# Will this change to a Trainium2 kernel pass its check?

The kernel runs 3 model parts in a row (bitnet, griffin, tinyllama) on the 8 cores of one Trainium2 chip. It is written with Tile and Bass and kept as a source tree under src/, which a build step joins into one file. The check builds it, runs it in the instruction-level simulator with the race detector on, and compares the outputs with a reference. The source before the change passes.

## The change

~~~diff
--- a/src/bitnet/attend.py
+++ b/src/bitnet/attend.py
@@ -13,7 +13,7 @@
         for b in range(2):
             one = both[:, h, b, :]
             nc.gpsimd.affine_select(one, one, [[-1, T]], ALU.is_ge, MASKED, base=HALF_T * h + 80 * b, channel_multiplier=1)
-    nc.gpsimd.tensor_copy(ar.sb("b_maskx")[:], both[:, bass.ds(k.core.half, 1), :, :].squeeze(1))
+    nc.gpsimd.tensor_copy(ar.sb("b_maskx")[:], both[:, bass.ds(k.core(nc.gpsimd).half, 1), :, :].squeeze(1))
 class Unit:
     def __init__(self, k, n, q, kT, v, mask, out):
         self.k, self.n, self.q, self.kT, self.v, self.mask, self.out = k, n, q, kT, v, mask, out
--- a/src/bitnet/blocks.py
+++ b/src/bitnet/blocks.py
@@ -5,7 +5,7 @@
     full = [[(2 * r + j, every[:, r, PARTS[j]]) for r in range(8)] for j in range(2)]
     return full + [[(16 + j, every[:, j::4, PARTS[2]]) for j in range(4)]]
 def mine(k, ps):
-    return ps[:, bass.ds(k.core.half * HALF_T, HALF_T)]
+    return ps[:, bass.ds(k.core(k.nc.vector).half * HALF_T, HALF_T)]
 def parts(own):
     return [own[:, p] for p in PARTS]
 def three_blocks(sums, parts_of, leave):
--- a/src/bitnet/load.py
+++ b/src/bitnet/load.py
@@ -3,10 +3,10 @@
 from src.common.dims import CORES, P, blocks
 def chunks(w, cols):
     return w[:, cols].rearrange("(k p) n -> p k n", p=P)
-def own(core):
-    return bass.ds(core.id * 256, 256)
-def extra(core):
-    return bass.ds(core.quad * P + 2048, P)
+def own(k):
+    return bass.ds(k.core(k.nc.sync).id * 256, 256)
+def extra(k):
+    return bass.ds(k.core(k.nc.sync).quad * P + 2048, P)
 def inputs(k):
     x = k.ins["bitnet_x"]
     k.cols.add("b_ga", k.ins["bitnet_g_a"].rearrange("(k p) -> k p", p=P))
@@ -20,27 +20,27 @@
         pieces += [(rope[:, i, :2, :], k.ins[name][:256].rearrange("(b p) n -> p b n", p=P)), (rope[:64, i, 2, :], k.ins[name][256:T])]
     k.stream.load(rope, pieces, "small")
 def residual(k):
-    ar, core, x = k.ar, k.core, k.ins["bitnet_x"]
+    ar, core, x = k.ar, k.core(k.nc.sync), k.ins["bitnet_x"]
     a, b, e = ar.sb("b_xown"), ar.sb("b_xownb"), ar.sb("b_xext")
-    k.stream.load(a, [(a[:], x[:256, own(core)].rearrange("(b p) n -> p b n", p=P))])
-    k.stream.load(b, [(b[:], x[256:T, own(core)])])
-    rows = x[bass.ds(core.half * HALF_T, HALF_T), extra(core)]
+    k.stream.load(a, [(a[:], x[:256, own(k)].rearrange("(b p) n -> p b n", p=P))])
+    k.stream.load(b, [(b[:], x[256:T, own(k)])])
+    rows = x[bass.ds(core.half * HALF_T, HALF_T), extra(k)]
     k.stream.load(e, [(e[:], rows.rearrange("(b p) n -> p b n", p=80))])
 def gains(k):
     gm = k.ins["bitnet_g_m"].rearrange("(k p) -> k p", p=P)
-    k.cols.add("b_gm", gm[bass.ds(k.core.id * 2, 2), :])
-    k.cols.add("b_gm", gm[bass.ds(k.core.quad + 16, 1), :])
+    k.cols.add("b_gm", gm[bass.ds(k.core(k.nc.sync).id * 2, 2), :])
+    k.cols.add("b_gm", gm[bass.ds(k.core(k.nc.sync).quad + 16, 1), :])
     k.cols.load("rows1", k.nc.sync)
 def kv(k):
     t = k.ar.sb("b_wkv")
     k.stream.load(t, [(t[:, :, s], chunks(k.ins[f"bitnet_w_{n}"], slice(0, KV_OWN))) for s, n in enumerate("kv")])
 def queries(k):
     w = k.ins["bitnet_w_q"]
-    for name, cols in (("b_wq", own(k.core)), ("b_wqx", extra(k.core))):
+    for name, cols in (("b_wq", own(k)), ("b_wqx", extra(k))):
         k.stream.load(k.ar.sb(name), [(k.ar.sb(name)[:], chunks(w, cols))])
-def out(k):
-    for name, cols in (("b_wo", own(k.core)), ("b_wox", extra(k.core))):
-        k.stream.load(k.ar.sb(name), [(k.ar.sb(name)[:], chunks(k.ins["bitnet_w_o"], cols))])
+def out(k, after=None):
+    for name, cols in (("b_wo", own(k)), ("b_wox", extra(k))):
+        k.stream.load(k.ar.sb(name), [(k.ar.sb(name)[:], chunks(k.ins["bitnet_w_o"], cols))], after=after)
 def up(k, part):
     t = k.ar.sb(f"b_wgu{part}")
     pieces = []
@@ -57,9 +57,9 @@
     k.stream.load(t, [(t[:, r], body[:, r, :, cols]) for r in range(CORES)], after=after)
     k.stream.load(u, [(u[:], tail[:, :, cols])], after=after)
 def down(k):
-    down_part(k, "b_wd", "b_wdt", own(k.core), None)
+    down_part(k, "b_wd", "b_wdt", own(k), None)
 def down_extra(k, after=None):
-    down_part(k, "b_wdx", "b_wdtx", extra(k.core), after)
+    down_part(k, "b_wdx", "b_wdtx", extra(k), after)
 def clear(k):
     nc, ar = k.nc, k.ar
     nc.gpsimd.memset(ar.sb("b_rope")[64:, :, 2, :], 0.0)
--- a/src/bitnet/norm_in.py
+++ b/src/bitnet/norm_in.py
@@ -1,5 +1,4 @@
 from src.bitnet.config import CHUNKS, D, EPS, SCALE, T
-from src.common.consts import warm
 from src.common.dims import ACT, ALU, BF, P, blocks
 from src.common.matmul import Turns
 from src.common.norms import columns_to_rows, rsqrt_mean
@@ -7,14 +6,12 @@
     return k.ar.sb(("b_x0", "b_x1", "b_x2r")[b])
 def turn_x(k):
     nc, ar = k.nc, k.ar
-    idle = warm(nc, ar, 7, 1)
     for c in range(CHUNKS):
         ps = ar.bank(c % 4, (P, T), k.f32)
         for b, (a, m) in enumerate(blocks(T)):
             nc.tensor.matmul(ps[:, a : a + m], x_rows(k, b)[:, c * P : c * P + P], ar.sb("ident")[:m, :m], start=True, stop=True)
-        warm(nc, ar, 7, 1, 256, idle)
         gain = k.cols.col("b_ga", c)
-        if c % 5 in (1, 3):
+        if c % 9 in (1, 3, 5, 7):
             nc.scalar.activation(ar.sb("b_xT")[:, c, :], ps[:], ACT.Copy, scale=gain)
         else:
             nc.vector.tensor_scalar(ar.sb("b_xT")[:, c, :], ps[:], gain, None, ALU.mult)
--- a/src/bitnet/qkv.py
+++ b/src/bitnet/qkv.py
@@ -14,11 +14,12 @@
 def pick(k):
     nc, ar = k.nc, k.ar
     got = k.ex.view("ex_b", 6 * KV_OWN).rearrange("p r (b s n) -> p b r s n", b=3, s=2)
-    for s, (row, name, copy) in enumerate((("b_kall", "b_krow", nc.vector.tensor_copy), ("b_vall", "b_v", nc.scalar.copy))):
+    for s, (row, name, engine) in enumerate((("b_kall", "b_krow", nc.vector), ("b_vall", "b_v", nc.scalar))):
         every, t = ar.sb(row), ar.sb(name)
+        copy = nc.scalar.copy if s else nc.vector.tensor_copy
         for b in range(3):
             copy(every[:, b].rearrange("p (r n) -> p r n", r=8), got[:, b, :, s, :])
-        copy(t[:, :, 0, :], every[:, :, bass.ds(k.core.pair * P, P)])
+        copy(t[:, :, 0, :], every[:, :, bass.ds(k.core(engine).pair * P, P)])
         copy(t[:, :, 1, :], every[:, :, 512:640])
 def turn_keys(k):
     nc, ar = k.nc, k.ar
@@ -51,10 +52,10 @@
     def piece(c):
         def go():
             s.add([(w[:, i, :], ar.sb("b_xT")[:, i, :]) for i in range(c, c + 4)])
-            if c + 4 == CHUNKS:
-                rotate(k, ar.sb("b_qT")[:, j, :], ps, ar.sb("b_cosq"), ar.sb("b_sinq"))
-                if j == 2:
-                    k.nc.vector.tensor_copy(ar.sb("b_qx")[:], mine(k, ar.sb("b_qT")[:, 2, :]))
         return go
-    return [piece(c) for c in range(0, CHUNKS, 4)]
+    def leave():
+        rotate(k, ar.sb("b_qT")[:, j, :], ps, ar.sb("b_cosq"), ar.sb("b_sinq"))
+        if j == 2:
+            k.nc.vector.tensor_copy(ar.sb("b_qx")[:], mine(k, ar.sb("b_qT")[:, 2, :]))
+    return [piece(c) for c in range(0, CHUNKS, 4)] + [lambda: None] * (j == 2) + [leave]
 
--- a/src/bitnet/up.py
+++ b/src/bitnet/up.py
@@ -46,7 +46,7 @@
     for part in acts:
         tail.add([(k.ar.sb("b_wgut")[:, c, :], a) for c, a in part])
     square_relu(k, ar.sb("b_hidt")[:], ps[:FF_TAIL], ps[64 : 64 + FF_TAIL], FF_TAIL)
-    k.ex.gather(k.ex.view("ex_t", T, rows=FF_TAIL), ar.sb("b_hidt")[:])
+    k.marks["hid"] = k.ex.gather(k.ex.view("ex_t", T, rows=FF_TAIL), ar.sb("b_hidt")[:])
 def leave(k, j, ps, landing):
     hid = k.ar.sb("b_hid")[:, j, :]
     square_relu(k, hid, ps[0][:], ps[1][:], P)
--- a/src/common/kit.py
+++ b/src/common/kit.py
@@ -4,8 +4,8 @@
 from src.common.rank0 import RowSink
 from src.common.stream import Stream
 class Core:
-    def __init__(self, nc):
-        self.id = nc.partition_id()
+    def __init__(self, value):
+        self.id = value
         self.pair = self.id // 2
         self.odd = self.id % 2
         self.quad = self.id % 4
@@ -13,13 +13,16 @@
 class Kit:
     def __init__(self, tc, stack, ins, outs, arena):
         self.tc, self.nc, self.ins, self.outs, self.ar = tc, tc.nc, ins, outs, arena
-        self.f32, self.core = F32, None
+        self.f32, self.cores = F32, {}
         self.ex = Exchange(tc, stack, arena)
         self.stream = Stream(tc)
         self.cols = Columns(tc.nc, arena)
         self.marks = {}
         self.sinks = [RowSink(self, f"rows{i}", out.shape) for i, out in enumerate(outs[:2])]
         self.ex.open()
-    def read_index(self):
-        self.core = Core(self.nc)
+    def read_index(self, *engines):
+        core = Core(self.nc.partition_id([e.engine for e in engines]))
+        self.cores.update({e.engine: core for e in engines})
+    def core(self, engine):
+        return self.cores[engine.engine]
 
--- a/src/common/rank0.py
+++ b/src/common/rank0.py
@@ -25,7 +25,7 @@
     def store(self, out):
         k, to = self.k, self.places[0]
         total = self.sent * sum(_mask(self.places[r], to).bit_count() for r in range(CORES))
-        with k.tc.If(k.core.id < 1):
+        with k.tc.If(k.core(k.nc.sync).id < 1):
             k.ex.cc.wait_inc(self.sem, total, acquire=[self.rows[:, :]])
             k.nc.sync.dma_start(out=out[:, :], in_=self.rows[:, :])
 
--- a/src/griffin/gates.py
+++ b/src/griffin/gates.py
@@ -17,12 +17,12 @@
 def gates(k, j, t, r, i):
     nc, ar, c = k.nc, k.ar, k.ar.sb("g_col")
     tr, ti, keep, left, iu = (t[:, n, :] for n in range(5))
-    f, f2 = c[:, 4 + j : 5 + j], c[:, 6 + j : 7 + j]
+    f = c[:, 4 + j : 5 + j]
     nc.scalar.activation(tr, r[:], ACT.Tanh, bias=c[:, j : j + 1], scale=0.5)
-    nc.scalar.activation(left, tr, ACT.Exp, bias=f2, scale=f2)
+    nc.scalar.activation(keep, tr, ACT.Exp, bias=f, scale=f)
     nc.scalar.activation(ti, i[:], ACT.Tanh, bias=c[:, 2 + j : 3 + j], scale=0.5)
-    nc.scalar.activation(keep, tr, ACT.Exp, bias=f, scale=f)
-    nc.vector.tensor_scalar(left, left, 1.0, -1.0, ALU.min, ALU.mult)
+    nc.vector.tensor_scalar(keep, keep, 1.0, None, ALU.min)
+    nc.vector.scalar_tensor_tensor(left, keep, -1.0, keep, ALU.mult, ALU.mult)
     nc.vector.scalar_tensor_tensor(iu, ti, 1.0, ar.sb("g_u")[:, j, :], ALU.add, ALU.mult)
 def scan(k, j, t):
     nc, ar, at = k.nc, k.ar, slice(j * T, j * T + T)
--- a/src/griffin/rates.py
+++ b/src/griffin/rates.py
@@ -10,5 +10,4 @@
     nc.scalar.activation(soft, e, ACT.Ln, bias=1.0)
     nc.vector.scalar_tensor_tensor(soft, rate, 0.0, soft, ALU.max, ALU.add)
     nc.vector.tensor_scalar(c[:, 4:6], soft, -0.5 * RATE, None, ALU.mult)
-    nc.vector.tensor_scalar(c[:, 6:8], soft, -RATE, None, ALU.mult)
 
--- a/src/schedule.py
+++ b/src/schedule.py
@@ -14,19 +14,19 @@
 from src.tinyllama import out as t_out
 from src.tinyllama import qkv as t_qkv
 def start(k):
-    k.nc.scalar.preload_act_table(ACT.Exp)
+    nc = k.nc
+    for engine in (nc.vector, nc.scalar):
+        k.read_index(engine)
+    nc.scalar.preload_act_table(ACT.Exp)
+    consts.make(nc, k.ar)
     load.clear(k)
-    consts.make(k.nc, k.ar)
     load.inputs(k)
-    k.read_index()
-    consts.warm(k.nc, k.ar, 7, 18)
+    k.read_index(nc.sync, nc.gpsimd)
+    consts.warm(nc, k.ar, 7, 16)
     load.kv(k)
     load.queries(k)
     load.residual(k)
     load.gains(k)
-    load.out(k)
-    for part in range(3):
-        load.up(k, part)
     attend.masks(k)
 def later_columns(k):
     g_load.columns(k)
@@ -44,6 +44,9 @@
     norm_in.turn_x(k)
     norm_in.stats(k)
     qkv.kv(k)
+    load.out(k, k.marks["kv"])
+    for part in range(3):
+        load.up(k, part)
     load.down(k)
     norm_in.rope_tables(k)
     weave = Weave()
@@ -62,10 +65,10 @@
     up.pack_tails(k)
     consts.warm(k.nc, k.ar, 4, 6)
     for t, name in (("g_wu", "w_u"), ("g_wy", "w_y"), ("g_wr", "w_r"), ("g_wi", "w_i")):
-        g_load.weight(k, t, name)
+        g_load.weight(k, t, name, k.marks["x2"])
     up.run(k)
     for t, name in (("g_wo", "w_o"), ("g_wg", "w_mgate"), ("g_wm", "w_mup")):
-        g_load.weight(k, t, name)
+        g_load.weight(k, t, name, k.marks["hid"])
     k.cols.turn("rows", 5)
     tables_of_all(k)
     down.run(k, enter.ready)
@@ -73,8 +76,9 @@
 def griffin(k):
     proj.run(k)
     consts.warm(k.nc, k.ar, 4, 10)
-    g_load.weight(k, "g_wd", "w_mdown", k.marks["y0"])
+    g_load.weight(k, "g_wd", "w_mdown", k.marks["u"])
     gates.run(k)
+    consts.warm(k.nc, k.ar, 4, 8)
     t_load.cache(k, "t_k", "tinyllama_k_past")
     down.rows(k)
     down.send(k)
--- a/src/tinyllama/enter.py
+++ b/src/tinyllama/enter.py
@@ -14,7 +14,7 @@
         k.ex.stack(ar.sb("ex_p1")[:, :B], ar.sb("t_part")[:])
 def mine(k):
     nc, ar = k.nc, k.ar
-    at = bass.ds(k.core.odd * NB, NB)
+    at = bass.ds(k.core(nc.vector).odd * NB, NB)
     every = k.ex.view("ex_b", 2 * B).rearrange("p r (j b) -> p (r j) b", j=2)
     nc.vector.tensor_copy(ar.sb("t_x")[:], every[:, :, at])
     nc.vector.tensor_copy(ar.sb("t_mine")[:], ar.sb("ex_p1")[:, at])
~~~

## Review

The change moves weight loads behind marks, splits the index read per engine, drops a warm tile in turn_x and reuses keep for left in gates. Which order of calls does src/schedule.py hold, and which marks exist around the moved loads?

~~~text
$ cat -n src/schedule.py | sed -n '1,80p'
1	from src.bitnet import attend, down, load, norm_in, out, qkv, up
2	from src.common import consts
3	from src.common.dims import ACT
4	from src.common.weave import Weave
5	from src.griffin import down as g_down
6	from src.griffin import enter, gates, proj, rates
7	from src.griffin import load as g_load
8	from src.griffin import out as g_out
9	from src.griffin import up as g_up
10	from src.tinyllama import attend as t_attend
11	from src.tinyllama import cache, tables
12	from src.tinyllama import enter as t_enter
13	from src.tinyllama import load as t_load
14	from src.tinyllama import out as t_out
15	from src.tinyllama import qkv as t_qkv
16	def start(k):
17	    k.nc.scalar.preload_act_table(ACT.Exp)
18	    load.clear(k)
19	    consts.make(k.nc, k.ar)
20	    load.inputs(k)
21	    k.read_index()
22	    consts.warm(k.nc, k.ar, 7, 18)
23	    load.kv(k)
24	    load.queries(k)
25	    load.residual(k)
26	    load.gains(k)
27	    load.out(k)
28	    for part in range(3):
29	        load.up(k, part)
30	    attend.masks(k)
31	def later_columns(k):
32	    g_load.columns(k)
33	    t_load.columns(k)
34	    k.cols.load("rows", k.nc.gpsimd)
35	def tables_of_all(k):
36	    rates.columns(k)
37	    proj.zero_pad(k)
38	    tables.rotation(k)
39	    tables.masks(k)
40	    tables.zero_queries(k)
41	def bitnet(k):
42	    start(k)
43	    k.cols.turn("rows0", 7)
44	    norm_in.turn_x(k)
45	    norm_in.stats(k)
46	    qkv.kv(k)
47	    load.down(k)
48	    norm_in.rope_tables(k)
49	    weave = Weave()
50	    weave.add(qkv.queries(k, 0) + qkv.queries(k, 1))
51	    weave.rest()
52	    norm_in.residual(k)
53	    weave.add(qkv.queries(k, 2))
54	    qkv.pick(k)
55	    weave.fill(2)
56	    qkv.turn_keys(k)
57	    k.cols.turn("rows1", 1)
58	    attend.run(k, weave)
59	    load.down_extra(k)
60	    out.run(k)
61	    later_columns(k)
62	    up.pack_tails(k)
63	    consts.warm(k.nc, k.ar, 4, 6)
64	    for t, name in (("g_wu", "w_u"), ("g_wy", "w_y"), ("g_wr", "w_r"), ("g_wi", "w_i")):
65	        g_load.weight(k, t, name)
66	    up.run(k)
67	    for t, name in (("g_wo", "w_o"), ("g_wg", "w_mgate"), ("g_wm", "w_mup")):
68	        g_load.weight(k, t, name)
69	    k.cols.turn("rows", 5)
70	    tables_of_all(k)
71	    down.run(k, enter.ready)
72	    k.nc.scalar.preload_act_table(ACT.Gelu_apprx_tanh)
73	def griffin(k):
74	    proj.run(k)
75	    consts.warm(k.nc, k.ar, 4, 10)
76	    g_load.weight(k, "g_wd", "w_mdown", k.marks["y0"])
77	    gates.run(k)
78	    t_load.cache(k, "t_k", "tinyllama_k_past")
79	    down.rows(k)
80	    down.send(k)
~~~

src/schedule.py shows the order: load.out and load.up leave start and follow qkv.kv, and marks kv, x2, hid and u become needed. Where in src are marks, core, after and warm used?

~~~text
$ grep -rnE 'marks|\.core|after|warm\(|read_index|g_col"|weave\.' src
src/griffin/gates.py:18:    nc, ar, c = k.nc, k.ar, k.ar.sb("g_col")
src/griffin/gates.py:33:    k.marks["g"] = k.ex.gather(k.ex.view("ex_a", OWN)[:, :, at], ar.sb("g_mix")[:, at])
src/griffin/proj.py:48:    k.marks["u"] = k.ex.gather(k.ex.view("ex_b", OWN, 4096)[:, :, at], ar.sb("g_ub")[:, at])
src/griffin/rates.py:4:    nc, c = k.nc, k.ar.sb("g_col")
src/griffin/plan.py:14:    Item("g_col", (P, 32), F32, B_DOWN, G_DOWN),
src/griffin/enter.py:11:    k.marks["y0"] = k.ex.gather(k.ex.view("ex_b", OWN)[:, :, at], ar.sb("g_xg")[:, at])
src/griffin/enter.py:17:    norms.rstd_sum(k.nc, k.ar, k.ar.sb("ex_p1")[:, :T], k.ar.sb("g_col")[:, 16:18], T, D, EPS, 5)
src/griffin/enter.py:19:    norms.rstd_spread(k.nc, k.ar, k.ar.sb("g_rstd"), k.ar.sb("g_col")[:, 16:18], T, 5)
src/griffin/up.py:28:    k.marks["hid"] = k.ex.gather(k.ex.view("ex_a", FF_BLOCKS * T)[:, :, j * T : (j + 1) * T], ar.sb("g_hid")[:, j, :])
src/griffin/load.py:4:def weight(k, t, name, after=None):
src/griffin/load.py:7:    k.stream.load(t, [(t[:], w)], after=after)
src/griffin/out.py:14:        k.marks["x2b"] = k.ex.gather(landing[:, :, at], ar.sb("g_x2g")[:, at])
src/griffin/out.py:20:    norms.rstd_sum(k.nc, k.ar, k.ar.sb("ex_p0")[:, :T], k.ar.sb("g_col")[:, 18:20], T, D, EPS, 5)
src/griffin/out.py:22:    norms.rstd_spread(k.nc, k.ar, k.ar.sb("g_rstd"), k.ar.sb("g_col")[:, 18:20], T, 5)
src/schedule.py:21:    k.read_index()
src/schedule.py:22:    consts.warm(k.nc, k.ar, 7, 18)
src/schedule.py:50:    weave.add(qkv.queries(k, 0) + qkv.queries(k, 1))
src/schedule.py:51:    weave.rest()
src/schedule.py:53:    weave.add(qkv.queries(k, 2))
src/schedule.py:55:    weave.fill(2)
src/schedule.py:63:    consts.warm(k.nc, k.ar, 4, 6)
src/schedule.py:75:    consts.warm(k.nc, k.ar, 4, 10)
src/schedule.py:76:    g_load.weight(k, "g_wd", "w_mdown", k.marks["y0"])
src/schedule.py:82:    t_load.weights(k, k.marks["x2b"])
src/common/rank0.py:28:        with k.tc.If(k.core.id < 1):
src/common/kit.py:16:        self.f32, self.core = F32, None
src/common/kit.py:20:        self.marks = {}
src/common/kit.py:23:    def read_index(self):
src/common/kit.py:24:        self.core = Core(self.nc)
src/common/stream.py:8:    def load(self, tile, pieces, queue="big", after=None):
src/common/stream.py:16:        if after is not None:
src/common/stream.py:17:            wait_for(self.tc, section, after, "the exchange goes first")
src/common/consts.py:17:def warm(nc, ar, bank, n, width=512, ps=None):
src/common/exchange.py:21:    def send(self, every, mine, pattern, after=None):
src/common/exchange.py:24:        if after is not None:
src/common/exchange.py:25:            wait_for(self.tc, self.cc.last_trigger, after, "the landing bytes are free")
src/common/exchange.py:29:    def gather(self, every, mine, after=None):
src/common/exchange.py:30:        return self.send(every, mine, "R p f -> S p R f", after)
src/common/exchange.py:31:    def stack(self, every, mine, after=None):
src/common/exchange.py:32:        return self.send(every, mine, "R p f -> S (R p) f", after)
(67 lines in all)
~~~

src/common/exchange.py and src/common/stream.py hold waits. How does an exchange trigger, and what does its send return?

~~~text
$ cat -n src/common/exchange.py | sed -n '1,32p'
1	from src.common.arena import Item
2	from src.common.dims import BF, CORES, F32, GROUPS, P
3	from src.common.order import wait_for
4	from src.common.stages import LAST, LOAD
5	SENDS = 40
6	BUFFERS = {"ex_a": (P, 9216, BF), "ex_b": (P, 9216, BF), "ex_t": (48, 2560, BF), "ex_p0": (CORES, 320, F32), "ex_p1": (CORES, 320, F32)}
7	ITEMS = [Item(n, (p, c), t, LOAD, LAST) for n, (p, c, t) in BUFFERS.items()]
8	class Exchange:
9	    def __init__(self, tc, stack, arena):
10	        self.tc, self.scope, self.ar = tc, stack, arena
11	        self.bufs = [arena.sb(n)[:] for n in BUFFERS]
12	    def claim(self, buf):
13	        self.bufs.append(buf)
14	    def open(self):
15	        self.cc = self.scope.enter_context(self.tc.collective(replica_groups=GROUPS, shared_outs=self.bufs, sems=SENDS))
16	        self.free = list(self.cc.sems)
17	    def view(self, name, width, at=0, rows=None):
18	        buf = self.ar.sb(name)
19	        n = buf.shape[0] if rows is None else rows
20	        return buf[:n, at : at + CORES * width].rearrange("p (r f) -> p r f", r=CORES)
21	    def send(self, every, mine, pattern, after=None):
22	        sem = self.free.pop(0)
23	        inc = self.cc.remote_dma_broadcast_einops(every, mine, remote_sem=sem, repeat=pattern)
24	        if after is not None:
25	            wait_for(self.tc, self.cc.last_trigger, after, "the landing bytes are free")
26	        sent = self.cc.last_trigger
27	        self.cc.wait_inc(sem, inc, acquire=[every])
28	        return sent
29	    def gather(self, every, mine, after=None):
30	        return self.send(every, mine, "R p f -> S p R f", after)
31	    def stack(self, every, mine, after=None):
32	        return self.send(every, mine, "R p f -> S (R p) f", after)
~~~

A mark is the last trigger of an exchange. How does the stream load place its wait, and on which queue?

~~~text
$ cat -n src/common/stream.py | sed -n '1,17p'
1	from src.common.order import wait_for
2	RING = {"big": 6, "small": 12}
3	class Stream:
4	    def __init__(self, tc):
5	        self.tc = tc
6	        self.sems = {q: [tc.alloc_semaphore(f"{q}{i}", fresh=True) for i in range(n)] for q, n in RING.items()}
7	        self.turn = dict.fromkeys(RING, 0)
8	    def load(self, tile, pieces, queue="big", after=None):
9	        nc = self.tc.nc
10	        engine = nc.sync if queue == "big" else nc.scalar
11	        sem = self.sems[queue][self.turn[queue] % RING[queue]]
12	        self.turn[queue] += 1
13	        with self.tc.tile_critical(done={(sem, 16 * len(pieces)): [tile[:]]}) as section:
14	            for out, in_ in pieces:
15	                engine.dma_start(out=out, in_=in_).then_inc(sem, 16)
16	        if after is not None:
17	            wait_for(self.tc, section, after, "the exchange goes first")
~~~

Hazards named: a queue cycle on sync through late loads and index reads; a register per engine; gates precision or a column f2. Which engines touch q, k, v in src/bitnet/qkv.py?

~~~text
$ cat -n src/bitnet/qkv.py | sed -n '1,59p'
1	from concourse import bass
2	from src.bitnet.blocks import mine
3	from src.bitnet.config import CHUNKS, KV_OWN, T
4	from src.common.dims import ALU, BF, P, blocks
5	from src.common.matmul import Sum, accumulate
6	def kv(k):
7	    nc, ar = k.nc, k.ar
8	    w, own = ar.sb("b_wkv"), ar.sb("b_kvrow")
9	    for b, (a, m) in enumerate(blocks(T)):
10	        ps = ar.bank((6, 5, 0)[b], (P, 2 * KV_OWN), k.f32)
11	        accumulate(nc, ps[:m], [(ar.sb("b_xT")[:, c, a : a + m], w[:, c].rearrange("p s n -> p (s n)")) for c in range(CHUNKS)])
12	        nc.vector.tensor_scalar(own[:m, b, :], ps[:m], ar.sb("b_stat")[:m, 3 + b : 4 + b], None, ALU.mult)
13	    k.marks["kv"] = k.ex.gather(k.ex.view("ex_b", 6 * KV_OWN), own[:].rearrange("p b n -> p (b n)"))
14	def pick(k):
15	    nc, ar = k.nc, k.ar
16	    got = k.ex.view("ex_b", 6 * KV_OWN).rearrange("p r (b s n) -> p b r s n", b=3, s=2)
17	    for s, (row, name, copy) in enumerate((("b_kall", "b_krow", nc.vector.tensor_copy), ("b_vall", "b_v", nc.scalar.copy))):
18	        every, t = ar.sb(row), ar.sb(name)
19	        for b in range(3):
20	            copy(every[:, b].rearrange("p (r n) -> p r n", r=8), got[:, b, :, s, :])
21	        copy(t[:, :, 0, :], every[:, :, bass.ds(k.core.pair * P, P)])
22	        copy(t[:, :, 1, :], every[:, :, 512:640])
23	def turn_keys(k):
24	    nc, ar = k.nc, k.ar
25	    row, out, tmp = (ar.sb(n) for n in ("b_krow", "b_krot", "b_ktmp"))
26	    lo, hi = row[:, :, :, :64], row[:, :, :, 64:]
27	    cos, sin = (ar.sb("b_rope")[:, i].unsqueeze(2).broadcast_to([P, 3, 2, 64]) for i in range(2))
28	    nc.vector.tensor_tensor(tmp[:, 0], hi, sin, ALU.mult)
29	    nc.vector.tensor_tensor(tmp[:, 1], lo, cos, ALU.mult)
30	    nc.vector.tensor_tensor(out[:, :, :, :64], tmp[:, 1], tmp[:, 0], ALU.subtract)
31	    nc.vector.tensor_tensor(tmp[:, 2], lo, sin, ALU.mult)
32	    nc.vector.tensor_tensor(tmp[:, 3], hi, cos, ALU.mult)
33	    nc.vector.tensor_tensor(out[:, :, :, 64:], tmp[:, 3], tmp[:, 2], ALU.add)
34	    for g in range(2):
35	        ps = ar.bank(2 + g, (P, T), BF)
36	        for b, (a, m) in enumerate(blocks(T)):
37	            nc.tensor.transpose(ps[:, a : a + m], out[:m, b, g, :], ar.sb("ident")[:m, :m])
38	        nc.scalar.copy(ar.sb("b_kT")[:, g, :], ps[:])
39	def rotate(k, out, ps, cos, sin):
40	    nc, ar = k.nc, k.ar
41	    a, b = ar.next("b_turn"), ar.next("b_turn")
42	    nc.vector.tensor_tensor(a[:], ps[:], cos[:], ALU.mult)
43	    nc.vector.tensor_tensor(b[:64], ps[64:], sin[64:], ALU.mult)
44	    nc.vector.tensor_tensor(b[64:], ps[:64], sin[:64], ALU.mult)
45	    nc.vector.tensor_tensor(out, a[:], b[:], ALU.add)
46	def queries(k, j):
47	    ar = k.ar
48	    ps = ar.bank((6, 7, 5)[j], (P, T), k.f32)
49	    s = Sum(k.nc, ps[:], CHUNKS)
50	    w = ar.sb("b_wqx") if j == 2 else ar.sb("b_wq")[:, :, j * P : j * P + P]
51	    def piece(c):
52	        def go():
53	            s.add([(w[:, i, :], ar.sb("b_xT")[:, i, :]) for i in range(c, c + 4)])
54	            if c + 4 == CHUNKS:
55	                rotate(k, ar.sb("b_qT")[:, j, :], ps, ar.sb("b_cosq"), ar.sb("b_sinq"))
56	                if j == 2:
57	                    k.nc.vector.tensor_copy(ar.sb("b_qx")[:], mine(k, ar.sb("b_qT")[:, 2, :]))
58	        return go
59	    return [piece(c) for c in range(0, CHUNKS, 4)]
~~~

The weave moves leave to a later piece. In which order does src/bitnet/attend.py read b_qT and b_qx against weave.fill, and which banks does it claim?

~~~text
$ cat -n src/bitnet/attend.py | sed -n '1,78p'
1	from concourse import bass
2	from src.bitnet.blocks import PARTS
3	from src.bitnet.config import HALF_T, OWN, T
4	from src.common.consts import MASKED
5	from src.common.dims import ACT, ALU, AXIS_X, BF, P, blocks
6	from src.common.matmul import accumulate
7	from src.common.weave import in_steps
8	def masks(k):
9	    nc, ar = k.nc, k.ar
10	    both = ar.sb("b_masks")
11	    nc.gpsimd.memset(both[:], 0.0)
12	    for h in range(2):
13	        for b in range(2):
14	            one = both[:, h, b, :]
15	            nc.gpsimd.affine_select(one, one, [[-1, T]], ALU.is_ge, MASKED, base=HALF_T * h + 80 * b, channel_multiplier=1)
16	    nc.gpsimd.tensor_copy(ar.sb("b_maskx")[:], both[:, bass.ds(k.core.half, 1), :, :].squeeze(1))
17	class Unit:
18	    def __init__(self, k, n, q, kT, v, mask, out):
19	        self.k, self.n, self.q, self.kT, self.v, self.mask, self.out = k, n, q, kT, v, mask, out
20	        self.m, self.keys = q.shape[1], kT.shape[1]
21	    def score(self):
22	        k, m, keys = self.k, self.m, self.keys
23	        nc, ar = k.nc, k.ar
24	        at, rows = self.mask
25	        self.s = ar.bank(self.n % 2, (P, T), k.f32)
26	        nc.tensor.matmul(self.s[:m, :keys], self.q, self.kT, start=True, stop=False)
27	        nc.tensor.matmul(self.s[:m, at : at + rows.shape[1]], ar.sb("ident")[:m, :m], rows, start=False, stop=True)
28	    def soft(self):
29	        k, m, keys = self.k, self.m, self.keys
30	        nc, ar = k.nc, k.ar
31	        self.st, self.e = ar.next("b_soft"), ar.next("b_p")
32	        nc.vector.reduce_max(self.st[:m, 0:1], self.s[:m, :keys], AXIS_X, negate=True)
33	        bias, total = self.st[:m, 0:1], self.st[:m, 1:2]
34	        nc.scalar.activation(self.e[:m, :keys], self.s[:m, :keys], ACT.Exp, bias=bias, accum_out=total)
35	    def turn(self):
36	        k, m, keys = self.k, self.m, self.keys
37	        nc, ar = k.nc, k.ar
38	        p = ar.next("b_p")
39	        nc.vector.reciprocal(self.st[:m, 2:3], self.st[:m, 1:2])
40	        nc.vector.tensor_scalar(p[:m, :keys], self.e[:m, :keys], self.st[:m, 2:3], None, ALU.mult)
41	        self.pT, ps = ar.next("b_pT"), ar.bank(2 + self.n % 2, (P, 3, P), BF)
42	        parts = blocks(keys)
43	        for c, (a, w) in enumerate(parts):
44	            nc.tensor.transpose(ps[:w, c, :m], p[:m, a : a + w], ar.sb("ident")[:m, :m])
45	        full = sum(w == P for _, w in parts)
46	        copy = nc.vector.tensor_copy if self.n % 2 else nc.scalar.copy
47	        copy(self.pT[:, :full, :m], ps[:, :full, :m])
48	        if full < len(parts):
49	            w = parts[-1][1]
50	            copy(self.pT[:w, full, :m], ps[:w, full, :m])
51	    def mix(self):
52	        k, m = self.k, self.m
53	        mix = k.ar.bank(4, (P, P), k.f32)
54	        accumulate(k.nc, mix[:, :m], [(self.v[:w, c, :], self.pT[:w, c, :m]) for c, (_, w) in enumerate(blocks(self.keys))])
55	        k.nc.scalar.copy(self.out, mix[:, :m])
56	def units(k):
57	    ar, out = k.ar, []
58	    for j in range(2):
59	        for a, m in blocks(T):
60	            q, to = ar.sb("b_qT")[:, j, a : a + m], ar.sb("b_mix")[:, j * T + a : j * T + a + m]
61	            mask = (a, ar.sb("tri")[:m, :m])
62	            out.append(Unit(k, len(out), q, ar.sb("b_kT")[:, 0, : a + m], ar.sb("b_v")[:, :, 0, :], mask, to))
63	    for b in range(2):
64	        at = slice(80 * b, 80 * b + 80)
65	        q, to = ar.sb("b_qx")[:, at], ar.sb("b_mix")[:, PARTS[2]][:, at]
66	        out.append(Unit(k, len(out), q, ar.sb("b_kT")[:, 1, :], ar.sb("b_v")[:, :, 1, :], (0, ar.sb("b_maskx")[:, b, :]), to))
67	    return out
68	def run(k, weave):
69	    us = units(k)
70	    def mix(i):
71	        us[i].mix()
72	        if i in (2, 5, 7):
73	            j = (2, 5, 7).index(i)
74	            k.marks["mix"] = k.ex.gather(k.ex.view("ex_a", OWN)[:, :, PARTS[j]], k.ar.sb("b_mix")[:, PARTS[j]])
75	    def score(i):
76	        us[i].score()
77	        weave.fill()
78	    in_steps([score, lambda i: us[i].soft(), lambda i: us[i].turn(), mix], len(us))
~~~

How many steps does weave.fill take at each call, and does anything drain the list at the end?

~~~text
$ cat -n src/common/weave.py | sed -n '1,16p'
1	class Weave:
2	    def __init__(self):
3	        self.todo = []
4	    def add(self, pieces):
5	        self.todo += pieces
6	    def fill(self, n=1):
7	        for piece in self.todo[:n]:
8	            piece()
9	        self.todo = self.todo[n:]
10	    def rest(self):
11	        self.fill(len(self.todo))
12	def in_steps(steps, n):
13	    for t in range(n + len(steps) - 1):
14	        for s, step in enumerate(steps):
15	            if 0 <= t - s < n:
16	                step(t - s)
~~~

The weave has 7 pieces against 2 plus 8 fills, so leave runs at score 4, before score 6 reads b_qx. What do gates.py lines outside the change do with keep, left and tr?

~~~text
$ cat -n src/griffin/gates.py | sed -n '1,33p'
1	from src.common.dims import ACT, ALU
2	from src.griffin.config import OWN, T
3	from src.griffin.proj import project
4	def run(k):
5	    ar, got = k.ar, {}
6	    tiles = [ar.next("g_gate") for _ in range(2)]
7	    def leave(i, ps):
8	        got[i] = ps
9	        if i % 2:
10	            gates(k, i // 2, tiles[i // 2], got[i - 1], ps)
11	    blocks = [(ar.sb(w), j) for j in range(2) for w in ("g_wr", "g_wi")]
12	    project(k, (0, 1, 6, 7), k.ex.view("ex_b", OWN, 4096), blocks, leave)
13	    for j in range(2):
14	        k.nc.scalar.activation(tiles[j][:, 3, :], tiles[j][:, 3, :], ACT.Sqrt, bias=1.0)
15	        scan(k, j, tiles[j])
16	    k.nc.scalar.preload_act_table(ACT.Gelu_apprx_tanh)
17	def gates(k, j, t, r, i):
18	    nc, ar, c = k.nc, k.ar, k.ar.sb("g_col")
19	    tr, ti, keep, left, iu = (t[:, n, :] for n in range(5))
20	    f, f2 = c[:, 4 + j : 5 + j], c[:, 6 + j : 7 + j]
21	    nc.scalar.activation(tr, r[:], ACT.Tanh, bias=c[:, j : j + 1], scale=0.5)
22	    nc.scalar.activation(left, tr, ACT.Exp, bias=f2, scale=f2)
23	    nc.scalar.activation(ti, i[:], ACT.Tanh, bias=c[:, 2 + j : 3 + j], scale=0.5)
24	    nc.scalar.activation(keep, tr, ACT.Exp, bias=f, scale=f)
25	    nc.vector.tensor_scalar(left, left, 1.0, -1.0, ALU.min, ALU.mult)
26	    nc.vector.scalar_tensor_tensor(iu, ti, 1.0, ar.sb("g_u")[:, j, :], ALU.add, ALU.mult)
27	def scan(k, j, t):
28	    nc, ar, at = k.nc, k.ar, slice(j * T, j * T + T)
29	    keep, left, iu, feed, trail = (t[:, n, :] for n in range(2, 7))
30	    nc.vector.scalar_tensor_tensor(feed, iu, 0.5, left, ALU.mult, ALU.mult)
31	    nc.vector.tensor_tensor_scan(trail, keep, feed, 0.0, ALU.mult, ALU.add)
32	    nc.vector.tensor_tensor(ar.sb("g_mix")[:, at], trail, ar.sb("g_side")[:, j, :], ALU.mult)
33	    k.marks["g"] = k.ex.gather(k.ex.view("ex_a", OWN)[:, :, at], ar.sb("g_mix")[:, at])
~~~

Open: the partition read now covers vector, scalar, sync and gpsimd. What do the sinks of src/common/rank0.py emit, and which engine works inside the If?

~~~text
$ cat -n src/common/rank0.py | sed -n '1,30p'
1	from concourse import mybir
2	from concourse.libnrt import PhysicalAddress, fabric_of
3	from src.common.dims import BF, CORES
4	NODE = 128
5	FABRIC = fabric_of("TRN2")
6	def _places():
7	    return {pa.to_logical(): pa for pa in map(PhysicalAddress.from_phys, range(NODE))}
8	def _mask(a, b):
9	    return FABRIC.reachable_engines(a.rid, a.se_id, b.rid, b.se_id)
10	class RowSink:
11	    def __init__(self, k, name, shape):
12	        self.k, self.places, self.sent = k, _places(), 0
13	        self.rows = k.nc.dram_tensor(name, list(shape), BF)
14	        k.ex.claim(self.rows[:, :])
15	    def send(self, pieces):
16	        self.sem = self.k.ex.free.pop(0)
17	        tc, cc = self.k.tc, self.k.ex.cc
18	        for arm in tc.SwitchCoreId([mybir.EngineType.Pool], n=NODE):
19	            rank = arm.logical % CORES
20	            to = self.places[arm.logical - rank]
21	            todo = pieces(rank, self.rows)
22	            for out, in_ in todo:
23	                cc.remote_dma(out, in_, remote_sem=self.sem, pid=to.pnc, routing_id=to.rid, dma_engine_mask=_mask(arm.pa, to))
24	        self.sent = len(todo)
25	    def store(self, out):
26	        k, to = self.k, self.places[0]
27	        total = self.sent * sum(_mask(self.places[r], to).bit_count() for r in range(CORES))
28	        with k.tc.If(k.core.id < 1):
29	            k.ex.cc.wait_inc(self.sem, total, acquire=[self.rows[:, :]])
30	            k.nc.sync.dma_start(out=out[:, :], in_=self.rows[:, :])
~~~

rank0.py puts a collective wait and a sync copy in the If. Does the hid mark in src/bitnet/up.py come from an exchange issued before the loads that wait on it, and does its work depend on a later sync load?

~~~text
$ cat -n src/bitnet/up.py | sed -n '1,53p'
1	from src.bitnet.blocks import moving
2	from src.bitnet.out import rstd_spread, rstd_sum
3	from src.bitnet.config import CHUNKS, FF_BLOCKS, FF_OWN, FF_TAIL, OWN, T
4	from src.common.dims import ACT, ALU, P
5	from src.common.matmul import Sum
6	def square_relu(k, out, gate, up, rows):
7	    nc, ar = k.nc, k.ar
8	    t = ar.next("b_act")
9	    a, b, c = (t[:rows, i, :] for i in range(3))
10	    rstd = ar.sb("b_rstd2")
11	    first = up.start_partition()
12	    nc.vector.scalar_tensor_tensor(a, gate, 0.0, rstd[:rows, :], ALU.max, ALU.mult)
13	    nc.vector.tensor_tensor(b, up, rstd[first : first + rows, :], ALU.mult)
14	    nc.scalar.activation(c, a, ACT.Square)
15	    nc.gpsimd.tensor_tensor(out, c, b, ALU.mult)
16	def weight(k, c, at):
17	    t = k.ar.sb(f"b_wgu{c % 2}")[:, c // 2] if c < 16 else k.ar.sb("b_wgu2")[:, c - 16]
18	    return t[:, at : at + P]
19	def pack_tails(k):
20	    t, first = k.ar.sb("b_wgut"), FF_BLOCKS * P
21	    k.nc.gpsimd.memset(t[:], 0.0)
22	    for part, chunks in enumerate((slice(0, 16, 2), slice(1, 16, 2), slice(16, 20))):
23	        for i in range(2):
24	            src = k.ar.sb(f"b_wgu{part}")[:, :, i * FF_OWN + first : (i + 1) * FF_OWN]
25	            k.nc.gpsimd.tensor_copy(t[:, chunks, 64 * i : 64 * i + FF_TAIL], src)
26	def run(k):
27	    ar, held = k.ar, None
28	    acts = moving(k.ex.view("ex_b", OWN))
29	    landing = k.ex.view("ex_a", FF_BLOCKS * T)
30	    for j in range(FF_BLOCKS):
31	        ps = [ar.bank((0, 1, 2, 3)[2 * (j % 2) + i], (P, T), k.f32) for i in range(2)]
32	        sums = [Sum(k.nc, p[:], CHUNKS) for p in ps]
33	        for n, part in enumerate(acts):
34	            for i in range(2):
35	                sums[i].add([(weight(k, c, i * FF_OWN + j * P), a) for c, a in part])
36	            if (j, n) == (1, 0):
37	                rstd_spread(k)
38	                leave(k, 0, held, landing)
39	        if j == 0:
40	            rstd_sum(k)
41	            held = ps
42	        else:
43	            leave(k, j, ps, landing)
44	    ps = ar.bank(5, (P, T), k.f32)
45	    tail = Sum(k.nc, ps[:], CHUNKS)
46	    for part in acts:
47	        tail.add([(k.ar.sb("b_wgut")[:, c, :], a) for c, a in part])
48	    square_relu(k, ar.sb("b_hidt")[:], ps[:FF_TAIL], ps[64 : 64 + FF_TAIL], FF_TAIL)
49	    k.ex.gather(k.ex.view("ex_t", T, rows=FF_TAIL), ar.sb("b_hidt")[:])
50	def leave(k, j, ps, landing):
51	    hid = k.ar.sb("b_hid")[:, j, :]
52	    square_relu(k, hid, ps[0][:], ps[1][:], P)
53	    k.ex.gather(landing[:, :, j * T : (j + 1) * T], hid)
~~~

The hid mark's gather follows tail matmuls on b_wgut, packed from b_wgu parts that precede the marked loads. Which callers use mine or another core value, and on which engine do they consume it?

~~~text
$ grep -rnE 'mine\(|[^_]core\b|bass\.ds' src
src/schedule.py:92:    t_enter.mine(k)
src/common/rank0.py:28:        with k.tc.If(k.core.id < 1):
src/common/kit.py:16:        self.f32, self.core = F32, None
src/common/kit.py:24:        self.core = Core(self.nc)
src/tinyllama/enter.py:15:def mine(k):
src/tinyllama/enter.py:17:    at = bass.ds(k.core.odd * NB, NB)
src/bitnet/down.py:15:        nc.vector.tensor_tensor(y[j], ps[j][:] if j < 2 else mine(k, ps[j]), x2[j], ALU.add)
src/bitnet/attend.py:16:    nc.gpsimd.tensor_copy(ar.sb("b_maskx")[:], both[:, bass.ds(k.core.half, 1), :, :].squeeze(1))
src/bitnet/attend.py:21:    def score(self):
src/bitnet/attend.py:75:    def score(i):
src/bitnet/attend.py:76:        us[i].score()
src/bitnet/attend.py:78:    in_steps([score, lambda i: us[i].soft(), lambda i: us[i].turn(), mix], len(us))
src/bitnet/load.py:6:def own(core):
src/bitnet/load.py:7:    return bass.ds(core.id * 256, 256)
src/bitnet/load.py:8:def extra(core):
src/bitnet/load.py:9:    return bass.ds(core.quad * P + 2048, P)
src/bitnet/load.py:23:    ar, core, x = k.ar, k.core, k.ins["bitnet_x"]
src/bitnet/load.py:25:    k.stream.load(a, [(a[:], x[:256, own(core)].rearrange("(b p) n -> p b n", p=P))])
src/bitnet/load.py:26:    k.stream.load(b, [(b[:], x[256:T, own(core)])])
src/bitnet/load.py:27:    rows = x[bass.ds(core.half * HALF_T, HALF_T), extra(core)]
src/bitnet/load.py:31:    k.cols.add("b_gm", gm[bass.ds(k.core.id * 2, 2), :])
src/bitnet/load.py:32:    k.cols.add("b_gm", gm[bass.ds(k.core.quad + 16, 1), :])
src/bitnet/load.py:39:    for name, cols in (("b_wq", own(k.core)), ("b_wqx", extra(k.core))):
src/bitnet/load.py:42:    for name, cols in (("b_wo", own(k.core)), ("b_wox", extra(k.core))):
src/bitnet/load.py:60:    down_part(k, "b_wd", "b_wdt", own(k.core), None)
src/bitnet/load.py:62:    down_part(k, "b_wdx", "b_wdtx", extra(k.core), after)
src/bitnet/qkv.py:21:        copy(t[:, :, 0, :], every[:, :, bass.ds(k.core.pair * P, P)])
src/bitnet/qkv.py:57:                    k.nc.vector.tensor_copy(ar.sb("b_qx")[:], mine(k, ar.sb("b_qT")[:, 2, :]))
src/bitnet/blocks.py:7:def mine(k, ps):
src/bitnet/blocks.py:8:    return ps[:, bass.ds(k.core.half * HALF_T, HALF_T)]
src/bitnet/out.py:13:        got = ps[j][:] if j < 2 else mine(k, ps[j])
src/bitnet/out.py:27:    half = mine(k, ar.sb("b_part"))
~~~

down.py line 15 uses mine on vector, but out.py lines 13 and 27 hide their consumer. Which engine reads got and half in src/bitnet/out.py?

~~~text
$ cat -n src/bitnet/out.py | sed -n '1,34p'
1	from src.bitnet.blocks import PARTS, mine, moving, parts, three_blocks
2	from src.bitnet.config import D, EPS, HALF_T, OWN, T
3	from src.common import norms
4	from src.common.dims import ACT, ALU, P
5	from src.common.matmul import Sum, accumulate
6	def run(k):
7	    nc, ar = k.nc, k.ar
8	    x2, x2g, sq, res = (parts(ar.sb(n)) for n in ("b_x2", "b_x2g", "b_sq", "b_xres"))
9	    acts = moving(k.ex.view("ex_a", OWN))
10	    landing = k.ex.view("ex_b", OWN)
11	    ps = [ar.bank((6, 7, 5)[j], (P, T), k.f32) for j in range(3)]
12	    def leave(j):
13	        got = ps[j][:] if j < 2 else mine(k, ps[j])
14	        nc.vector.tensor_tensor(x2[j], got, res[j], ALU.add)
15	        nc.vector.tensor_scalar(x2g[j], x2[j], k.cols.col("b_gm", j), None, ALU.mult)
16	        k.marks["x2"] = k.ex.gather(landing[:, :, PARTS[j]], x2g[j])
17	        nc.scalar.activation(sq[j], x2[j], ACT.Square)
18	    def pairs(j):
19	        w = ar.sb("b_wo")[:, :, j * P : j * P + P] if j < 2 else ar.sb("b_wox")
20	        return [[(w[:, c, :], a) for c, a in part] for part in acts]
21	    three_blocks([Sum(nc, p[:], 20) for p in ps], pairs, leave)
22	    part = ar.bank(4, (1, T + HALF_T), k.f32)
23	    one = ar.sb("ones")[:, :1]
24	    accumulate(nc, part[:, :T], [(one, sq[j]) for j in range(2)])
25	    accumulate(nc, part[:, T:], [(one, sq[2])])
26	    nc.vector.tensor_copy(ar.sb("b_part")[:], part[:, :T])
27	    half = mine(k, ar.sb("b_part"))
28	    nc.vector.tensor_tensor(half, half, part[:, T:], ALU.add)
29	    k.ex.stack(ar.sb("ex_p0")[:, :T], ar.sb("b_part")[:])
30	def rstd_sum(k):
31	    ar = k.ar
32	    norms.rstd_sum(k.nc, ar, ar.sb("ex_p0")[:, :T], ar.sb("b_stat")[:, 6:9], T, D, EPS, 4)
33	def rstd_spread(k):
34	    norms.rstd_spread(k.nc, k.ar, k.ar.sb("b_rstd2"), k.ar.sb("b_stat")[:, 6:9], T, 4)
~~~

In src/bitnet/out.py lines 14 and 28 vector reads got and half, which fits the vector index. Engines of the If condition stay unproven. Does the changed kernel pass the whole check?

## Verdict

1. The change splits the core index by engine, delays weight loads behind exchange marks, moves query rotation in the weave, drops idle matmuls and derives left from keep.
2. Index: the grep for mine and core, with the listings of out.py and qkv.py, shows vector users in down.py 15, out.py 14 and 28, qkv.py 57, gpsimd in attend.py 16, vector and scalar in pick. They match the changed lines.
3. Load cycle: kv comes from b_wkv, loaded before; x2 needs b_wo and b_wox, ahead of the g loads; hid needs b_wgut, packed from b_wgu parts loaded before. A mark is a send trigger (exchange.py 26), and each marked send reads tiles loaded before, so no cycle shows.
4. Weave: 5 matmul pieces, one empty and leave make 7; fill(2) and five scores reach leave at score 4, before unit 6 reads b_qx at score 6. attend.py uses banks 0 to 4, not 5.
5. Gates: min comes before the product, so 1 minus keep squared is not negative. Columns 6 and 7 lose their reader too.
6. Bank 4: the warm after gates follows a warm before gates, whose banks are 0, 1, 6, 7.
7. Open: rank0.py 28 now has a condition on sync and gpsimd alone. The arm holds a collective wait and a sync copy, so those engines likely suffice. This weighs most; it likely passes.

Forecast: passes.

## The check

~~~text
tile_stack_bitnet_griffin_tinyllama.py: 43 modules, 1500 lines
Relative error of output 0 in the simulator: 5.188e-03
Relative error of output 1 in the simulator: 6.666e-03
Relative error of output 2 in the simulator: 6.726e-03
1 passed
~~~

## What the pass rests on

The run passed, so the If condition on sync and gpsimd, left open in the verdict, held. The order of leave against score 6 is the change's own guard for b_qx. What does the check report when leave is written just after that score?

The changed list for j = 2 has 5 matmul pieces, 1 empty piece and leave; fill(2) and the fill after each score put leave at score 4, before unit 6 reads b_qx at score 6. With 3 empty pieces leave is piece 9, run by the fill after score 6. The matmul of unit 6 is then written ahead of the only writer of b_qx, the copy in leave, so it should read b_qx before that copy has run.

~~~diff
--- a/src/bitnet/qkv.py
+++ b/src/bitnet/qkv.py
@@ -57,5 +57,5 @@
         rotate(k, ar.sb("b_qT")[:, j, :], ps, ar.sb("b_cosq"), ar.sb("b_sinq"))
         if j == 2:
             k.nc.vector.tensor_copy(ar.sb("b_qx")[:], mine(k, ar.sb("b_qT")[:, 2, :]))
-    return [piece(c) for c in range(0, CHUNKS, 4)] + [lambda: None] * (j == 2) + [leave]
+    return [piece(c) for c in range(0, CHUNKS, 4)] + [lambda: None] * (3 * (j == 2)) + [leave]
 
~~~

Bad read: the simulator likely stops at the score matmul of unit 6, attend.py line 26, because b_qx is uninitialized or its bytes were last written through another tensor.

~~~text
tile_stack_bitnet_griffin_tinyllama.py: 43 modules, 1500 lines
E   concourse.bass_interp.WorkerFailure: Worker process crashed during simulation: 1 (exit code 1), 2 (exit code 1), 3 (exit code 1), 4 (exit code 1), 5 (exit code 1), 6 (exit code 1), 7 (exit code 1), 8 (exit code 1)
E   Worker 1 raised RuntimeError: Attempt to read data for sbuf tensor b_qx_92_599 (id: 60) accessed memory that's potentially conflicting with
E     - b_junk_52_337 (debug: Some(OpDebugInfo(OpDebugInfoData { op_name: None, tensorizer_id: None, filename: Some("tile_stack_bitnet_griffin_tinyllama.py"), lineno: Some(79), bass_funcname: Some("common_arena__Arena._tile"), kernel_name: Some("test_tile_stack_bitnet_griffin_tinyllama:timed_kernel"), 
E    [len(self.mem_ids) = 183]
E   caused by RuntimeError: in instruction I-4021: OpDebugInfo(OpDebugInfoData { op_name: None, tensorizer_id: None, filename: Some("tile_stack_bitnet_griffin_tinyllama.py"), lineno: Some(473), bass_funcname: Some("bitnet_attend__Unit.score"), kernel_name: Some("test_tile_stack_bitnet_griffin_tinyllama:timed_kernel"), 
E   (The other workers' errors are in this exception's `raised`, and on stderr.)
1 failed
~~~

## Why

In src/bitnet/qkv.py, the changed list for j = 2 holds five matmul pieces, one empty piece and leave. After fill(2), the fills that follow each score in src/bitnet/attend.py reach leave at score 4, so the copy into b_qx is written ahead of score 6, where unit 6 reads it. With three empty pieces leave came just after score 6, and the check failed in Unit.score: the read of b_qx met bytes potentially conflicting with b_junk. That run bears out this order alone; the runs do not isolate the delayed loads, the split of the core index, the If condition or the gates formula. In these runs, the kernel held where the copy into b_qx was written before score 6 and failed where it was written after it.

Read before the verdict: src/schedule.py:1-80, src/common/exchange.py:1-32, src/common/stream.py:1-17, src/bitnet/qkv.py:1-59, src/bitnet/attend.py:1-78, src/common/weave.py:1-16, src/griffin/gates.py:1-33, src/common/rank0.py:1-30, src/bitnet/up.py:1-53, src/bitnet/out.py:1-34.
